# Will this change to a Trainium2 kernel pass its check?

The kernel runs 3 model parts in a row (pe, gru, lumina) on the 8 cores of one Trainium2 chip. It is written with Tile and Bass and kept as a source tree under src/, which a build step joins into one file. The check builds it, runs it in the instruction-level simulator with the race detector on, and compares the outputs with a reference. The source before the change passes.

## The change

~~~diff
--- a/src/common/results.py
+++ b/src/common/results.py
@@ -5,9 +5,10 @@
         self.name, self.pieces = name, []
         self.buf = k.nc.dram_tensor(f"rows_{name}", [CORES, rows, width], BF)
         self.got = k.tc.alloc_semaphore(f"got_{name}")
-    def send(self, k, at, n, src, ready):
+    def send(self, k, at, n, src, *ready):
         key = f"{self.name}_{at}"
-        k.pool.after(*ready)
+        for line, mark in ready:
+            k.pool.after(line, mark)
         k.x.send(key, self.buf[:, at : at + n, :], src, repeat="R p f -> S R p f")
         self.pieces.append(key)
     def arrived(self, k, line):
--- a/src/common/softmax.py
+++ b/src/common/softmax.py
@@ -26,8 +26,8 @@
     for i in range(count):
         inst = nc.tensor.matmul(ps[:, i * P : (i + 1) * P], lhsT=m[:, i : i + 1], rhs=k.sb.k_minus[:, :], start=True, stop=True)
     ring.written[u] = k.pe.mark(inst)
-    k.act.after(k.pe, ring.written[u])
-    ring.read[u] = (k.act, k.act.mark(nc.scalar.copy(q_row, ps)))
+    k.dve.after(k.pe, ring.written[u])
+    ring.read[u] = (k.dve, k.dve.mark(nc.vector.tensor_copy(q_row, ps)))
     return ring.read[u][1]
 def score_unit(k, ring, q, keys, n, scale, probs, probs_free):
     nc = k.nc
--- a/src/lumina/attention.py
+++ b/src/lumina/attention.py
@@ -1,7 +1,8 @@
 from src.common import softmax
 from src.common.names import ACT, AXIS, P
+from src.common.warm import warm
 from src.lumina.config import HEADS, SCALE, TILES, TOKENS
-BANKS_MAX, BANK_ROWS, BANKS_SCORE, BANKS_OUT = (3, 4, 5), (6, 7), (0, 1, 2), (3, 4, 5)
+BANKS_MAX, BANK_ROWS, BANKS_SCORE, BANKS_OUT, BANK_SPARE = (3, 4, 5), (6,), (0, 1, 2), (3, 4, 5), 7
 def run(k, turns, v):
     nc, sb = k.nc, k.sb
     maxima, rows, probs, done = {}, {}, {}, {}
@@ -13,12 +14,13 @@
             inst = nc.tensor.matmul(ps[:, t * TOKENS : (t + 1) * TOKENS], lhsT=sb.l_qa[:, h, t * P : (t + 1) * P], rhs=sb.l_ka[:, h], start=True, stop=True)
         k.dve.after(k.pe, k.pe.mark(inst))
         maxima[h] = k.dve.mark(nc.vector.reduce_max(out=sb.l_m2[:, 2 * h : 2 * h + 2], in_=ps.rearrange("p (t n) -> p t n", t=TILES), axis=AXIS.X))
+    warm(k, BANK_SPARE, 3)
     ring = softmax.Pass(BANK_ROWS)
     for h in range(HEADS):
         rows[h] = softmax.max_rows(k, sb.l_m2[:, 2 * h : 2 * h + 2], maxima[h], TILES, ring, sb.l_qa[64:65, h])
     for h in range(HEADS):
         ps = sb.bank(BANKS_SCORE[h])
-        k.pe.after(k.act, rows[h])
+        k.pe.after(k.dve, rows[h])
         for t in range(TILES):
             inst = nc.tensor.matmul(ps[:, t * TOKENS : (t + 1) * TOKENS], lhsT=sb.l_ka[:, h, t * P : (t + 1) * P], rhs=sb.l_qa[:, h], start=True, stop=True)
         k.act.after(k.pe, k.pe.mark(inst))
@@ -27,6 +29,7 @@
         k.pe.after(k.dve, maxima[h])
         for t in range(TILES):
             done[h] = softmax.value_unit(k, sb.bank(BANKS_OUT[h])[:, 0:TOKENS], sb.l_va[:, t, h], sb.l_PT[:, h, t], probs[h], t == 0, t == TILES - 1)
+    warm(k, BANK_SPARE, 8)
     mixed = {}
     for group in ((0, 1), (2,)):
         slot = group[0] // 2
--- a/src/lumina/enter.py
+++ b/src/lumina/enter.py
@@ -12,7 +12,7 @@
     copier.after(k.pe, k.pe.mark(inst))
     copy = k.nc.scalar.copy if copier is k.act else k.nc.vector.tensor_copy
     return copier.mark(copy(out.rearrange("p c t -> p (c t)"), ps))
-def norm_and_send(k, g, rows_mark, behind):
+def norm_and_send(k, g, rows_mark):
     nc, sb = k.nc, k.sb
     y = sb.g_y1[0:32, 1]
     k.dve.after(k.act, rows_mark)
@@ -31,17 +31,15 @@
     k.pe.after(k.dve, g.tails[6])
     x = turn(k, y, (k.act, rows_mark), BANK_X, sb.l_xT[:, :, :], k.act)
     k.pool.after(k.dve, turn(k, sb.l_n[0:32, :], (k.dve, n), BANK_N, sb.l_nT[:, :, :], k.dve))
-    k.x.gather("nall", sb.l_nall[:, :, :, :].rearrange("p r c t -> p r (c t)"), sb.l_nT[:, :, :].rearrange("p c t -> p (c t)"), (k.pool, behind))
+    k.x.gather("nall", sb.l_nall[:, :, :, :].rearrange("p r c t -> p r (c t)"), sb.l_nT[:, :, :].rearrange("p c t -> p (c t)"), (k.pool, "mod"))
     return x
 def load_angles(k):
     batch = Batch(k.tc, "l_angles")
     k.pool.after(k.pe, k.down_done)
     load.angles(k, batch)
     return batch
-def tables(k, batch, free):
+def tables(k, batch):
     sb = k.sb
-    for line, mark in free:
-        k.pe.after(line, mark)
     batch.done(k.pool)
     angles = rope.Tables(sb.l_angx, BANK_ANGLES)
     angles.add(k, [(sb.l_angn[:, i], out[:, :].rearrange("p (c s b) -> p s c b", s=2, b=16)) for i, out in enumerate((sb.l_cosT, sb.l_sinT))])
--- a/src/lumina/layer.py
+++ b/src/lumina/layer.py
@@ -9,18 +9,12 @@
     k.x.arrived(k.sp, "nall")
     for key, out, in_ in load.mlp_weights(k):
         k.stream.push(key, out, in_, [(k.pe, k.down_done)])
-class Beside:
+class Angles:
     def __init__(self, k):
-        self.k, self.batch, self.angles = k, enter.load_angles(k), None
-    def turn_angles(self, first):
-        self.angles = enter.tables(self.k, self.batch, first)
-        self.k.pe.after(self.k.act, self.angles)
-    def calls(self, first):
-        free = []
-        return [lambda: free.extend(first()), lambda: self.turn_angles(free)]
-def heads(k, early, angles, x, y1):
-    sb = k.sb
-    y1.send(k, 0, 64, sb.g_y1[0:64, 0], (k.act, early()))
+        self.batch, self.mark = enter.load_angles(k), None
+    def make(self, k):
+        self.mark = enter.tables(k, self.batch)
+def heads(k, angles):
     ones = enter.blank(k)
     warm(k, BANK_SPARE, 8)
     h = enter.spread(k, mod.gains(k))
--- a/src/lumina/mlp.py
+++ b/src/lumina/mlp.py
@@ -1,7 +1,7 @@
 from src.common.names import ACT, P
 from src.lumina import mod, reduce
 from src.lumina.config import GATE_M, HC, KC, OWN, TOKENS
-BANKS_GATE, BANKS_UP, BANKS_DOWN, BANK_SUM, BANK_ROWS = (0, 2), (1, 6), (3, 4, 5, 7), 0, 1
+BANKS_GATE, BANKS_UP, BANKS_DOWN, BANK_SUM, BANKS_ROWS = (0, 2), (1, 6), (3, 4, 5, 7), 0, (1, 2)
 def hidden(k):
     nc, sb = k.nc, k.sb
     silu, hid = {}, {}
@@ -43,10 +43,15 @@
     k.dve.chain(nc.vector.tensor_mul(sb.l_c2[:, :, :], ff, gate))
     k.dve.after(k.dve, x2_mark)
     y = k.dve.mark(nc.vector.tensor_add(sb.l_y[:, :, :], sb.l_c2[:, :, :], sb.l_x2[:, :, :]))
-    ps = sb.bank_bf(BANK_ROWS, 2)[0:32]
+    low, high = (sb.bank_bf(b)[0:32] for b in BANKS_ROWS)
     k.pe.after(k.dve, y)
     for c in range(KC):
-        inst = nc.tensor.transpose(ps[:, c * P : (c + 1) * P], sb.l_y[:, c], sb.k_ident[:, :])
-    k.act.after(k.pe, k.pe.mark(inst))
-    return k.act.mark(nc.scalar.copy(sb.l_yn[:, :], ps[:, 0 : KC * P]))
+        inst = nc.tensor.transpose((low, high)[c // 6][:, (c % 6) * P : (c % 6 + 1) * P], sb.l_y[:, c], sb.k_ident[:, :])
+    turned, half = k.pe.mark(inst), KC * P // 2
+    k.act.after(k.pe, turned)
+    k.dve.after(k.pe, turned)
+    return (
+        (k.act, k.act.mark(nc.scalar.copy(sb.l_yn[:, 0:half], low[:, 0:half]))),
+        (k.dve, k.dve.mark(nc.vector.tensor_copy(sb.l_yn[:, half : 2 * half], high[:, 0:half]))),
+    )
 
--- a/src/lumina/mod.py
+++ b/src/lumina/mod.py
@@ -28,7 +28,9 @@
     for j in blocks:
         inst = chunk(k, j, silu)
     return k.pe.mark(inst)
-def send(k, mark):
+def send(k, mark, past):
+    for line, m in past:
+        k.pool.after(line, m)
     nc, sb = k.nc, k.sb
     k.dve.after(k.pe, mark)
     k.pool.after(k.dve, read := k.dve.mark(nc.vector.tensor_add(sb.l_modown[:, :], sb.bank(BANK)[:, 0:9], vectors.col(k, "lumina_b_mod", 0, 9))))
--- a/src/lumina/plan.py
+++ b/src/lumina/plan.py
@@ -22,10 +22,10 @@
     ("l_c0", 3872, (P, 12), F32, "start", "gru"),
     ("l_n", L0, (P, 768), BF, "l_in", "l_in"),
     ("l_nT", L0 + 1536, (P, 6, 32), BF, "l_in", "l_in"),
-    ("l_nall", L0 + 2304, (P, 8, 6, 32), BF, "gru_out", "l_in"),
+    ("l_nall", L0 + 7680, (P, 8, 6, 32), BF, "up", "l_in"),
     ("l_xT", L1, (P, 6, 32), BF, "l_in", "l_wo"),
-    ("l_angx", W0 + 84480, (P, 8, 2, 32, 2), BF, "gru", "gru"),
-    ("l_angn", W0 + 86528, (P, 2, 2, 32), BF, "gru", "gru"),
+    ("l_angx", W0 + 84480, (P, 8, 2, 32, 2), BF, "gru", "l_in"),
+    ("l_angn", W0 + 86528, (P, 2, 2, 32), BF, "gru", "l_in"),
     ("l_cosT", W0 + 86784, (P, 256), BF, "gru", "l_qkv"),
     ("l_sinT", W0 + 87296, (P, 256), BF, "gru", "l_qkv"),
     ("l_recv", V0, (P, 8, 384), BF, "l_in", "l_down"),
@@ -59,7 +59,7 @@
     ("l_yn", V0 + 30464, (32, 1536), BF, "l_down", "end"),
 )
 HEADS_USE = (
-    "k_mats", "k_eps", "k_minus", "v_cols", "pe_y0", "g_w_o", "g_hC", "g_b_o", "g_y1", "l_mod", "l_g1", "l_g2", "l_nall", "l_hT", "l_cosT", "l_sinT",
+    "k_mats", "k_eps", "k_minus", "v_cols", "l_mod", "l_g1", "l_g2", "l_nall", "l_hT", "l_cosT", "l_sinT",
     "l_sq", "l_rs", "l_ln", "l_qg", "l_t1", "l_t2", "l_qa", "l_ka", "l_va", "l_PT", "l_lnr", "l_rl", "l_m2", "l_mix", "l_send", "l_recv", "l_w_qkv",
     "l_w_o", "l_w_gate", "l_w_up", "l_w_down",
 )
--- a/src/pe/attention.py
+++ b/src/pe/attention.py
@@ -4,7 +4,7 @@
 PIECES = ((0, 640), (640, 640))
 BANKS_MAX, BANKS_SCORE, BANKS_OUT = (0, 2), (4, 5), (6, 7)
 JOBS = [(j, h) for j in range(len(CHUNKS)) for h in range(2)]
-LEAD = 3
+LEAD = 1
 LATER = (1, 3)
 class State:
     def __init__(self):
@@ -29,7 +29,7 @@
     _, _, t0, n, _, _ = CHUNKS[j]
     probs = (sb.pe_PT0, sb.pe_PT1)[h]
     if t == 0:
-        k.pe.after(k.act, s.rows[job])
+        k.pe.after(k.dve, s.rows[job])
     free = (k.pe, s.weighed.get((j - 1, h, t)))
     s.scored[job, t] = softmax.score_unit(k, s.score_ring, sb.pe_qa[:, h, t0 : t0 + n], sb.pe_ka[:, h, t * P : (t + 1) * P], n, SCALE, probs[:, t, 0:n], free)
 def value(k, s, job, t):
--- a/src/pe/first.py
+++ b/src/pe/first.py
@@ -2,7 +2,7 @@
 from src.pe import norm, project
 from src.pe.config import CHUNKS, TILES, by_block
 PRODUCTS = {5: 0, 9: 1, 11: 2}
-ANGLES = {5: 0, 8: 1, 10: 2}
+ANGLES = {6: 0, 8: 1, 10: 2}
 ROTATE = {9: 0, 11: 1, 13: 2}
 IDLE = {2: 10, 3: 3, 4: 3, 5: 3, 10: 2}
 def blank(k):
--- a/src/pe/layer.py
+++ b/src/pe/layer.py
@@ -56,7 +56,7 @@
             warm(k, 6, 4)
     h2 = output.run(k, x_mark, s, idle)
     tables.use(k, tables.GELU)
-    act, x2_mark = mlp.up(k, h2, (mod.BANK, mod.send(k, k.mod)))
+    act, x2_mark = mlp.up(k, h2, (mod.BANK, mod.send(k, k.mod, h2)))
     tables.use(k, tables.GATES)
     for line in (k.act, k.dve):
         k.x.departed(line, k.x.sent)
--- a/src/pe/plan.py
+++ b/src/pe/plan.py
@@ -41,6 +41,6 @@
     ("pe_rstd", A0 + 17920, (P, 2, 160), F32, "wo", "wo"),
     ("pe_hid", A0 + 29184, (P, 32, 160), BF, "up", "down"),
     ("pe_y0", A0 + 19200, (P, 8, 160), BF, "down", "gru_out"),
-    ("pe_y0n", A0 + 21760, (P, 2, 1024), BF, "down", "gru"),
+    ("pe_y0n", A0 + 21760, (P, 2, 1024), BF, "down", "gru_out"),
 )
 
--- a/src/schedule.py
+++ b/src/schedule.py
@@ -15,20 +15,20 @@
     y0, y1, y2 = Rows(k, "y0", 160, 1024), Rows(k, "y1", 96, 768), Rows(k, "y2", 32, 1536)
     with trunk(k, "trunk"):
         y, entry = pe.run(k)
-        beside = lumina.Beside(k)
-        def rows_of_y0():
-            wide, narrow = mlp.rows(k, y)
-            y0.send(k, 0, 128, sb.pe_y0n[:, 0], (k.act, wide))
-            y0.send(k, 128, 32, sb.pe_y0n[0:32, 1], (k.dve, narrow))
-            return (k.act, wide), (k.dve, narrow)
-        g, late, early = gru.run(k, entry, beside.calls(rows_of_y0))
-        x = enter.norm_and_send(k, g, late, y0.pieces[-1])
+        angles = lumina.Angles(k)
+        g, late, early = gru.run(k, entry)
+        x = enter.norm_and_send(k, g, late)
+        wide, narrow = mlp.rows(k, y)
+        y0.send(k, 0, 128, sb.pe_y0n[:, 0], (k.act, wide))
+        y0.send(k, 128, 32, sb.pe_y0n[0:32, 1], (k.dve, narrow))
         y1.send(k, 64, 32, sb.g_y1[0:32, 1], (k.act, late))
+        y1.send(k, 0, 64, sb.g_y1[0:64, 0], (k.act, early()))
+        angles.make(k)
+    with passage(k, "heads", plan.HEADS_USE, (y0, y1)):
+        lumina.prefetch_late(k)
+        lumina.heads(k, angles.mark)
+        y1.arrived(k, k.sp)
         y0.arrived(k, k.sp)
-    with passage(k, "heads", plan.HEADS_USE, (y1,)):
-        lumina.prefetch_late(k)
-        lumina.heads(k, early, beside.angles, x, y1)
-        y1.arrived(k, k.sp)
     y1.store(k, k.outs[1], 6, 0)
     with passage(k, "middle", plan.MIDDLE_USE):
         x2 = lumina.middle(k, x)
@@ -36,7 +36,7 @@
     y0.store(k, k.outs[0], 10, 0)
     with passage(k, "tail", plan.TAIL_USE, (y2,)):
         rows = mlp_of_lumina.run(k, x2, sent)
-        y2.send(k, 0, 32, sb.l_yn[:, :], (k.act, rows))
+        y2.send(k, 0, 32, sb.l_yn[:, :], *rows)
         k.x.departed(k.pool, k.x.sent)
         y2.arrived(k, k.sp)
     y2.store(k, k.outs[2], 2, 0)
~~~

## Review

The printed change moves memory in src/lumina/plan.py, reorders src/schedule.py and shifts work between engines. Which tiles and byte ranges does src/lumina/plan.py hold, and for which stages do they live?

~~~text
$ cat -n src/lumina/plan.py | sed -n '1,80p'
1	from src.common.names import BF, F32, P
2	from src.pe.plan import A0
3	W0 = 68608
4	V0 = 4096
5	L0, L1 = A0, A0 + 29184 + 18048
6	ROWS = (
7	    ("l_w_qkv", W0, (P, 12, 576), BF, "down", "l_qkv"),
8	    ("l_w_o", W0 + 13824, (P, 2, 1536), BF, "down", "l_wo"),
9	    ("l_w_mod0", A0 + 29184, (P, 12, 640), BF, "wo", "wo"),
10	    ("l_w_mod3", A0 + 44544, (P, 12, 128), BF, "wo", "wo"),
11	    ("l_w_mod1", 4096, (P, 12, 256), BF, "att", "wo"),
12	    ("l_w_mod2", A0 + 20736, (P, 12, 128), BF, "wo", "wo"),
13	    ("l_w_gate", W0 + 47616, (P, 12, 512), BF, "gru", "l_ff"),
14	    ("l_w_up", W0 + 59904, (P, 12, 512), BF, "gru", "l_ff"),
15	    ("l_w_down", W0 + 72192, (P, 4, 1536), BF, "gru", "l_down"),
16	    ("l_silu", 3264, (P, 12), BF, "start", "wo"),
17	    ("l_modown", 3296, (P, 9), F32, "start", "gru"),
18	    ("l_mod", 3360, (P, 8, 9), F32, "start", "end"),
19	    ("l_g1", 3648, (P, 12), F32, "start", "end"),
20	    ("l_g2", 3712, (P, 12), F32, "start", "end"),
21	    ("l_th", 3776, (P, 12), F32, "start", "gru"),
22	    ("l_c0", 3872, (P, 12), F32, "start", "gru"),
23	    ("l_n", L0, (P, 768), BF, "l_in", "l_in"),
24	    ("l_nT", L0 + 1536, (P, 6, 32), BF, "l_in", "l_in"),
25	    ("l_nall", L0 + 2304, (P, 8, 6, 32), BF, "gru_out", "l_in"),
26	    ("l_xT", L1, (P, 6, 32), BF, "l_in", "l_wo"),
27	    ("l_angx", W0 + 84480, (P, 8, 2, 32, 2), BF, "gru", "gru"),
28	    ("l_angn", W0 + 86528, (P, 2, 2, 32), BF, "gru", "gru"),
29	    ("l_cosT", W0 + 86784, (P, 256), BF, "gru", "l_qkv"),
30	    ("l_sinT", W0 + 87296, (P, 256), BF, "gru", "l_qkv"),
31	    ("l_recv", V0, (P, 8, 384), BF, "l_in", "l_down"),
32	    ("l_h2all", V0 + 6144, (P, 8, 12, 32), BF, "l_in", "l_ff"),
33	    ("l_hT", V0 + 12288, (P, 12, 256), BF, "l_in", "l_qkv"),
34	    ("l_sq", V0 + 18432, (P, 3, 256), BF, "l_qkv", "l_qkv"),
35	    ("l_rs", V0 + 19968, (P, 3, 256), F32, "l_qkv", "l_qkv"),
36	    ("l_ln", V0 + 23040, (P, 3, 256), F32, "l_qkv", "l_qkv"),
37	    ("l_qg", V0 + 26112, (P, 3, 256), BF, "l_qkv", "l_qkv"),
38	    ("l_t1", V0 + 27648, (P, 3, 256), BF, "l_qkv", "l_qkv"),
39	    ("l_t2", V0 + 29184, (P, 3, 256), BF, "l_qkv", "l_qkv"),
40	    ("l_qa", V0 + 30720, (P, 3, 256), BF, "l_in", "l_att"),
41	    ("l_ka", V0 + 32256, (P, 3, 256), BF, "l_in", "l_att"),
42	    ("l_va", V0 + 33792, (P, 2, 3, 128), BF, "l_in", "l_att"),
43	    ("l_PT", V0 + 35328, (P, 3, 2, 256), BF, "l_att", "l_att"),
44	    ("l_lnr", V0 + 38400, (P, 2, 256), F32, "l_att", "l_att"),
45	    ("l_rl", V0 + 40448, (P, 2, 256), F32, "l_att", "l_att"),
46	    ("l_m2", V0 + 42496, (P, 6), BF, "l_att", "l_att"),
47	    ("l_mix", V0 + 42528, (P, 2, 256), BF, "l_att", "l_wo"),
48	    ("l_send", V0 + 43552, (P, 8, 12, 32), BF, "l_wo", "l_down"),
49	    ("l_x2", V0 + 18432, (P, 12, 32), F32, "l_wo", "l_down"),
50	    ("l_x2b", V0 + 19968, (P, 12, 32), BF, "l_wo", "l_wo"),
51	    ("l_c", V0 + 20736, (P, 12, 32), F32, "l_wo", "l_wo"),
52	    ("l_sq2", V0 + 22272, (P, 12, 32), BF, "l_wo", "l_wo"),
53	    ("l_rstd", V0 + 23040, (P, 2, 32), F32, "l_wo", "l_wo"),
54	    ("l_h2", V0 + 23296, (P, 12, 32), BF, "l_wo", "l_wo"),
55	    ("l_hid", V0 + 24064, (P, 4, 256), BF, "l_ff", "l_down"),
56	    ("l_sg", V0 + 26112, (P, 2, 256), F32, "l_ff", "l_ff"),
57	    ("l_c2", V0 + 28160, (P, 12, 32), F32, "l_down", "l_down"),
58	    ("l_y", V0 + 29696, (P, 12, 32), BF, "l_down", "end"),
59	    ("l_yn", V0 + 30464, (32, 1536), BF, "l_down", "end"),
60	)
61	HEADS_USE = (
62	    "k_mats", "k_eps", "k_minus", "v_cols", "pe_y0", "g_w_o", "g_hC", "g_b_o", "g_y1", "l_mod", "l_g1", "l_g2", "l_nall", "l_hT", "l_cosT", "l_sinT",
63	    "l_sq", "l_rs", "l_ln", "l_qg", "l_t1", "l_t2", "l_qa", "l_ka", "l_va", "l_PT", "l_lnr", "l_rl", "l_m2", "l_mix", "l_send", "l_recv", "l_w_qkv",
64	    "l_w_o", "l_w_gate", "l_w_up", "l_w_down",
65	)
66	MIDDLE_USE = ("k_mats", "k_eps", "l_mod", "l_g2", "l_recv", "l_x2", "l_xT", "l_x2b", "l_c", "l_sq2", "l_rstd", "l_h2", "l_h2all")
67	TAIL_USE = (
68	    "k_mats", "l_mod", "l_recv", "l_x2", "l_h2all", "l_w_gate", "l_w_up", "l_w_down", "l_sg", "l_hid", "l_send", "l_c2", "l_y", "l_yn",
69	)
~~~

The lines list each tile with offset, shape, type, first and last stage: l_nall moves to L0 + 7680, where L0 equals A0, and holds 8 x 6 x 32 two-byte values, 3072 bytes per partition, so it ends at A0 + 10752. Which trunk tiles in src/pe/plan.py lie in A0 + 7680 to A0 + 10752?

~~~text
$ cat -n src/pe/plan.py | sed -n '1,60p'
1	from src.common.names import BF, F32, P
2	W_QKV, W_O, W_UP, W_DN, A0 = 4096, 10240, 26624, 92160, 157696
3	X_TILES = W_DN + 45056
4	DN_HEAD = 16
5	ROWS = (
6	    ("w_qkv", W_QKV, (P, 3, 8, P), BF, "start", "qkv"),
7	    ("w_o", W_O, (P, 8, 1024), BF, "start", "wo"),
8	    ("w_up", W_UP, (P, 8, 8, 512), BF, "start", "up"),
9	    ("w_dn", W_DN, (P, DN_HEAD, 1024), BF, "start", "down"),
10	    ("w_dn_tail", W_DN + DN_HEAD * 2048, (P, 32 - DN_HEAD, 1024), BF, "att", "down"),
11	    ("pe_x", X_TILES, (P, 10, 1024), BF, "start", "qkv"),
12	    ("pe_hT", A0, (P, 8, 1280), BF, "start", "qkv"),
13	    ("pe_hn", W_DN + 32768, (P, 4, 1024), BF, "start", "qkv"),
14	    ("pe_qb", A0 + 24576, (P, 2, 512), BF, "start", "qkv"),
15	    ("pe_t1", A0 + 26624, (P, 2, 512), BF, "start", "qkv"),
16	    ("pe_t2", W_DN + 40960, (P, 2, 512), BF, "start", "qkv"),
17	    ("pe_cvb", A0 + 28672, (P, P), F32, "start", "qkv"),
18	    ("pe_qa", A0 + 29184, (P, 2, 1280), BF, "start", "att"),
19	    ("pe_ka", A0 + 34304, (P, 2, 1280), BF, "start", "att"),
20	    ("pe_va", A0 + 39424, (P, 10, 256), BF, "start", "att"),
21	    ("pe_cosT", A0 + 44544, (P, 1280), BF, "start", "qkv"),
22	    ("pe_sinT", A0 + 47104, (P, 1280), BF, "start", "qkv"),
23	    ("pe_mixall", A0 + 49664, (P, 8, 160), BF, "start", "wo"),
24	    ("v_bqkv", A0 + 53504, (1, 3, P), BF, "start", "qkv"),
25	    ("pe_angn", A0 + 52224, (P, 2, 10, 32), BF, "start", "qkv"),
26	    ("pe_angx", W_DN + 43008, (P, 8, 2, 32, 2), BF, "start", "qkv"),
27	    ("pe_PT0", A0, (P, 10, 512), BF, "att", "att"),
28	    ("pe_PT1", A0 + 10240, (P, 10, 512), BF, "att", "att"),
29	    ("pe_m2", A0 + 20480, (P, 2, 4, 2), F32, "att", "att"),
30	    ("pe_m1", A0 + 20608, (P, 2, 4), BF, "att", "att"),
31	    ("pe_ln", A0 + 20672, (P, 512), F32, "att", "att"),
32	    ("pe_rl", A0 + 22720, (P, 512), F32, "att", "att"),
33	    ("pe_mix", A0 + 24768, (P, 8, 160), BF, "att", "wo"),
34	    ("pe_xo", A0 + 44544, (P, 2, 1024), BF, "att", "att"),
35	    ("pe_xT", A0 + 52224, (P, 8, 160), BF, "att", "wo"),
36	    ("pe_x2", A0, (P, 8, 160), F32, "wo", "down"),
37	    ("pe_x2b", A0 + 5120, (P, 8, 160), BF, "wo", "wo"),
38	    ("pe_c", A0 + 7680, (P, 8, 160), F32, "wo", "wo"),
39	    ("pe_sq", A0 + 12800, (P, 8, 160), BF, "wo", "wo"),
40	    ("pe_h2", A0 + 15360, (P, 8, 160), BF, "wo", "up"),
41	    ("pe_rstd", A0 + 17920, (P, 2, 160), F32, "wo", "wo"),
42	    ("pe_hid", A0 + 29184, (P, 32, 160), BF, "up", "down"),
43	    ("pe_y0", A0 + 19200, (P, 8, 160), BF, "down", "gru_out"),
44	    ("pe_y0n", A0 + 21760, (P, 2, 1024), BF, "down", "gru"),
45	)
~~~

The change puts l_nall at A0 + 7680 with first stage up instead of gru_out. Which files make up src/?

~~~text
$ wc -l src/*
    1 src/NAME
  206 src/build.py
   34 src/common/arena.py
   30 src/common/consts.py
   26 src/common/exchange.py
   29 src/common/lines.py
    7 src/common/names.py
   43 src/common/norm.py
   23 src/common/results.py
   40 src/common/rope.py
   14 src/common/sections.py
   49 src/common/softmax.py
   23 src/common/stream.py
    6 src/common/tables.py
   57 src/common/vectors.py
    4 src/common/warm.py
    5 src/gru/config.py
   30 src/gru/layer.py
   18 src/gru/load.py
   21 src/gru/output.py
   23 src/gru/plan.py
   27 src/gru/state.py
   98 src/gru/steps.py
   44 src/lumina/attention.py
   10 src/lumina/config.py
   64 src/lumina/enter.py
   32 src/lumina/layer.py
   22 src/lumina/load.py
   51 src/lumina/mlp.py
   41 src/lumina/mod.py
   45 src/lumina/output.py
   69 src/lumina/plan.py
   62 src/lumina/project.py
   19 src/lumina/reduce.py
   35 src/main.py
   84 src/pe/attention.py
   13 src/pe/config.py
   46 src/pe/first.py
   66 src/pe/layer.py
   32 src/pe/load.py
   61 src/pe/mlp.py
   42 src/pe/norm.py
   49 src/pe/output.py
   45 src/pe/plan.py
   82 src/pe/project.py
   42 src/schedule.py
 1870 total
~~~

The plans show that l_nall shares A0 + 7680 to A0 + 10752 with pe_c, whose bytes run from A0 + 7680 to A0 + 12800 in stage wo. A peer can write l_nall remotely, so how does src/common/exchange.py gate a gather, and what does its last argument guarantee?

~~~text
$ cat -n src/common/exchange.py | sed -n '1,26p'
1	class Exchange:
2	    def __init__(self, tc, nc):
3	        self.tc, self.nc = tc, nc
4	        self.left, self.sent = tc.alloc_semaphore("exchange_left"), 0
5	        self.came = {}
6	    def send(self, key, dst, src, behind=None, **pattern):
7	        if behind:
8	            self.arrived(*behind)
9	        sem = self.tc.alloc_semaphore(f"came_{key}")
10	        self.nc.gpsimd.remote_dma_broadcast_einops(dst, src, sem, self.left, **pattern)
11	        self.sent += self.nc.gpsimd.remote_dma_broadcast_local_sem_inc
12	        self.came[key] = (sem, 16)
13	        return self.sent
14	    def gather(self, key, dst, src, behind=None):
15	        return self.send(key, dst, src, behind, repeat="R p f -> S p R f")
16	    def scatter(self, key, dst, src, behind=None):
17	        return self.send(key, dst, src, behind, rearrange="R p S f -> S p R f")
18	    def arrived(self, line, key):
19	        sem, value = self.came[key]
20	        if line.seen.get(key, 0) < value:
21	            line.e.wait_ge(sem, value)
22	            line.seen[key] = value
23	    def departed(self, line, sent):
24	        if line.seen.get("left", 0) < sent:
25	            line.e.wait_ge(self.left, sent)
26	            line.seen["left"] = sent
~~~

Exchange.arrived makes a line wait until the key's semaphore reaches 16, unless that line has already waited for it. The lists name trunk tiles and three passages, while src/schedule.py now hands both y0 and y1 to the heads passage. How do the trunk and the passages of src/common/sections.py bound the tiles in Tile's eyes?

~~~text
$ cat -n src/common/sections.py | sed -n '1,14p'
1	from contextlib import contextmanager
2	def trunk(k, name):
3	    return k.tc.tile_critical(name=name)
4	@contextmanager
5	def passage(k, name, uses, rows=()):
6	    fin = k.tc.alloc_semaphore(f"fin_{name}")
7	    lines = (k.pe, k.act, k.dve, k.pool, k.sp)
8	    done = {(fin, len(lines)): k.sb.whole(uses)}
9	    done |= {(r.got, 1): [r.buf[:, :, :]] for r in rows}
10	    with k.tc.tile_critical(name=name, done=done):
11	        yield
12	        for line in lines:
13	            line.after(line, line.n)
14	            line.e.nop().then_inc(fin, 1)
~~~

Each of the passage's five lines increments fin at its end, and the tiles it uses are done when fin reaches 5; y0 now joins the heads passage. The new gating argument of the nall gather is the key mod. What do enter.norm_and_send, enter.load_angles and enter.tables read, write and wait for in src/lumina/enter.py, and on which banks?

~~~text
$ cat -n src/lumina/enter.py | sed -n '1,64p'
1	from src.common import consts, norm, rope
2	from src.common.lines import Batch
3	from src.common.names import ALU, P
4	from src.lumina import load, mod
5	from src.lumina.config import EPS, KC, SHIFT_A, XC
6	BANK_X, BANK_N, BANK_ANGLES = 5, 6, 7
7	def turn(k, rows, mark, bank, out, copier):
8	    ps = k.sb.bank_bf(bank)[:, 0 : XC * 32]
9	    k.pe.after(*mark)
10	    for c in range(XC):
11	        inst = k.nc.tensor.transpose(ps[:, c * 32 : (c + 1) * 32], rows[:, c * P : (c + 1) * P], k.sb.k_ident[0:32, 0:32])
12	    copier.after(k.pe, k.pe.mark(inst))
13	    copy = k.nc.scalar.copy if copier is k.act else k.nc.vector.tensor_copy
14	    return copier.mark(copy(out.rearrange("p c t -> p (c t)"), ps))
15	def norm_and_send(k, g, rows_mark, behind):
16	    nc, sb = k.nc, k.sb
17	    y = sb.g_y1[0:32, 1]
18	    k.dve.after(k.act, rows_mark)
19	    for i in range(2):
20	        inst = nc.vector.bn_stats(sb.v_st[0:32, 0, i], y[:, 384 * i : 384 * i + 384])
21	    k.dve.chain(inst)
22	    stats = k.dve.mark(nc.vector.bn_aggr(sb.v_mv[0:32, 0], sb.v_st[0:32, 0].rearrange("p a b -> p (a b)")))
23	    rs = sb.v_rs[0:32, 0:1]
24	    k.pool.after(k.dve, stats)
25	    k.pool.chain(nc.gpsimd.tensor_scalar_add(rs, sb.v_mv[0:32, 0, 1:2], EPS))
26	    root = k.pool.mark(consts.inverse_root(k, rs, 1, 32))
27	    k.dve.after(k.pool, root)
28	    k.dve.after(k.dve, stats)
29	    n = k.dve.mark(nc.vector.tensor_scalar(out=sb.l_n[0:32, :], in0=y, scalar1=sb.v_mv[0:32, 0, 0:1], scalar2=rs, op0=ALU.subtract, op1=ALU.mult))
30	    k.pe.after(k.act, g.heads[6])
31	    k.pe.after(k.dve, g.tails[6])
32	    x = turn(k, y, (k.act, rows_mark), BANK_X, sb.l_xT[:, :, :], k.act)
33	    k.pool.after(k.dve, turn(k, sb.l_n[0:32, :], (k.dve, n), BANK_N, sb.l_nT[:, :, :], k.dve))
34	    k.x.gather("nall", sb.l_nall[:, :, :, :].rearrange("p r c t -> p r (c t)"), sb.l_nT[:, :, :].rearrange("p c t -> p (c t)"), (k.pool, behind))
35	    return x
36	def load_angles(k):
37	    batch = Batch(k.tc, "l_angles")
38	    k.pool.after(k.pe, k.down_done)
39	    load.angles(k, batch)
40	    return batch
41	def tables(k, batch, free):
42	    sb = k.sb
43	    for line, mark in free:
44	        k.pe.after(line, mark)
45	    batch.done(k.pool)
46	    angles = rope.Tables(sb.l_angx, BANK_ANGLES)
47	    angles.add(k, [(sb.l_angn[:, i], out[:, :].rearrange("p (c s b) -> p s c b", s=2, b=16)) for i, out in enumerate((sb.l_cosT, sb.l_sinT))])
48	    return angles.copied
49	def blank(k):
50	    nc, sb = k.nc, k.sb
51	    nc.vector.memset(sb.l_qa[64:128, :, :], 0.0)
52	    nc.vector.memset(sb.l_ka[64:128, :, :], 1.0)
53	    return k.dve.mark(nc.vector.memset(sb.l_va[:, :, :, :], 1.0))
54	def spread(k, gains):
55	    sb, marks = k.sb, []
56	    k.act.after(k.dve, gains)
57	    k.dve.after(k.dve, gains)
58	    for line in (k.dve, k.act):
59	        k.x.arrived(line, "nall")
60	    for c in range(KC):
61	        dst = sb.l_hT[:, c].rearrange("p (r t) -> p r t", t=32)
62	        line = (k.dve, k.act)[c % 2]
63	        marks.append((line, norm.affine(k, line, dst, sb.l_nall[:, :, c % XC], sb.l_g1[:, c : c + 1], mod.vector(k, SHIFT_A, c))))
64	    return marks
~~~

The stages put pe_y0 and pe_y0n next to the gru stages, and mlp.rows now runs after enter.norm_and_send. Which banks, waits and engines does mlp.rows in src/pe/mlp.py use?

~~~text
$ cat -n src/pe/mlp.py | sed -n '1,61p'
1	from src.common import vectors
2	from src.common.names import ACT, ALU, P
3	from src.pe.config import HIDDEN, KC, OWN
4	from src.pe.plan import DN_HEAD
5	HC = HIDDEN // P
6	BANKS = (0, 1, 2, 3, 6, 7, 4, 5)
7	BANKS_ROWS = (4, 7)
8	def up(k, ready, busy):
9	    nc, sb = k.nc, k.sb
10	    act = {}
11	    for line, mark in ready:
12	        k.pe.after(line, mark)
13	    for j in range(HC):
14	        ps = sb.bank(BANKS[j % 8])[:, 0:OWN]
15	        if j % 4 == 0:
16	            k.stream.wait(k.pe, f"w_up{j // 4}")
17	        k.pe.after(k.act, act.get(j - 8))
18	        k.pe.after(k.dve, busy[1] if BANKS[j % 8] == busy[0] else None)
19	        for c in range(KC):
20	            inst = nc.tensor.matmul(ps, lhsT=sb.w_up[:, j // 4, c, (j % 4) * P : (j % 4 + 1) * P], rhs=sb.pe_h2[:, c], start=(c == 0), stop=(c == KC - 1))
21	        k.act.after(k.pe, k.pe.mark(inst))
22	        act[j] = k.act.mark(nc.scalar.activation(out=sb.pe_hid[:, j], in_=ps, func=ACT.Gelu_apprx_tanh, bias=vectors.col(k, "pe_b_up", j), scale=1.0))
23	        if j % 4 == 3:
24	            k.up_done[j // 4] = k.pe.n
25	    bias = sb.v_bdls[:, :].unsqueeze(2).broadcast_to([P, KC, OWN])
26	    k.dve.after(*ready[0])
27	    return act, k.dve.mark(nc.vector.tensor_tensor(out=sb.pe_x2[:, :, :], in0=sb.pe_x2[:, :, :], in1=bias, op=ALU.add))
28	def down(k, act, x2_mark, follow):
29	    nc, sb = k.nc, k.sb
30	    y = {}
31	    for m in range(KC):
32	        ps = sb.bank(BANKS[m % 4])[:, 0:OWN]
33	        k.pe.after(k.act, act[24 + m % 4])
34	        k.pe.after(k.dve, y.get(m - 4))
35	        for j in range(HC):
36	            if m == 0:
37	                k.pe.after(k.act, act[j])
38	                if j % 4 == 0:
39	                    k.stream.wait(k.pe, f"w_dn{j // 4}")
40	            w = sb.w_dn[:, j] if j < DN_HEAD else sb.w_dn_tail[:, j - DN_HEAD]
41	            inst = nc.tensor.matmul(ps, lhsT=w[:, m * P : (m + 1) * P], rhs=sb.pe_hid[:, j], start=(j == 0), stop=(j == HC - 1))
42	        k.dve.after(k.pe, k.pe.mark(inst))
43	        k.dve.after(k.dve, x2_mark)
44	        y[m] = k.dve.mark(
45	            nc.vector.scalar_tensor_tensor(out=sb.pe_y0[:, m], in0=ps, scalar=vectors.col(k, "pe_ls_m", m), in1=sb.pe_x2[:, m], op0=ALU.mult, op1=ALU.add)
46	        )
47	        follow(m, y[m])
48	    k.down_done = k.pe.n
49	    return y
50	def rows(k, y):
51	    nc, sb = k.nc, k.sb
52	    a, b = sb.bank_bf(BANKS_ROWS[0]), sb.bank_bf(BANKS_ROWS[1])[0:32]
53	    for m in range(KC):
54	        k.pe.after(k.dve, y[m])
55	        nc.tensor.transpose(a[:, m * P : (m + 1) * P], sb.pe_y0[:, m, 0:P], sb.k_ident[:, :])
56	        inst = nc.tensor.transpose(b[:, m * P : (m + 1) * P], sb.pe_y0[:, m, P:OWN], sb.k_ident[:, :])
57	    turned = k.pe.mark(inst)
58	    k.act.after(k.pe, turned)
59	    k.dve.after(k.pe, turned)
60	    wide = k.act.mark(nc.scalar.copy(sb.pe_y0n[:, 0], a))
61	    return wide, k.dve.mark(nc.vector.tensor_copy(sb.pe_y0n[0:32, 1], b))
~~~

The mod gather now carries the marks of h2 as its gate. How do mod.send and the readers of the mod gather in src/lumina/mod.py order themselves?

~~~text
$ cat -n src/lumina/mod.py | sed -n '1,41p'
1	from src.common import vectors
2	from src.common.names import ACT, P
3	from src.lumina.config import GAIN_A, GAIN_M, KC
4	BANK = 7
5	def vector(k, which, c=0, count=1):
6	    at = KC * which + c
7	    return k.sb.l_mod[:, :, :].rearrange("p r j -> p (r j)")[:, at : at + count]
8	def condition(k, cols):
9	    nc, sb = k.nc, k.sb
10	    cond = vectors.col(k, "lumina_cond", 0, KC)
11	    k.act.after(*cols)
12	    k.pool.after(*cols)
13	    k.pool.after(k.act, k.act.mark(nc.scalar.activation(out=sb.l_th[:, :], in_=cond, func=ACT.Tanh, scale=0.5)))
14	    k.pool.chain(nc.gpsimd.tensor_mul(sb.l_c0[:, :], sb.l_th[:, :], cond))
15	    k.pool.chain(nc.gpsimd.tensor_add(sb.l_c0[:, :], sb.l_c0[:, :], cond))
16	    return k.pool.mark(nc.gpsimd.tensor_scalar_mul(sb.l_silu[:, :], sb.l_c0[:, :], 0.5))
17	def chunk(k, j, silu):
18	    nc, sb = k.nc, k.sb
19	    w, key, at = {5: (sb.l_w_mod2, "l_mod2", 0), 6: (sb.l_w_mod1, "l_mod0", 0), 7: (sb.l_w_mod1, "l_mod0", 1), 8: (sb.l_w_mod3, "l_mod3", 0)}.get(
20	        j, (sb.l_w_mod0, "l_mod1", j)
21	    )
22	    k.pe.after(k.pool, silu)
23	    k.stream.wait(k.pe, key)
24	    for c in range(KC):
25	        inst = nc.tensor.matmul(sb.bank(BANK)[:, j : j + 1], lhsT=w[:, c, at * P : (at + 1) * P], rhs=sb.l_silu[:, c : c + 1], start=(c == 0), stop=(c == KC - 1))
26	    return inst
27	def columns(k, silu, blocks):
28	    for j in blocks:
29	        inst = chunk(k, j, silu)
30	    return k.pe.mark(inst)
31	def send(k, mark):
32	    nc, sb = k.nc, k.sb
33	    k.dve.after(k.pe, mark)
34	    k.pool.after(k.dve, read := k.dve.mark(nc.vector.tensor_add(sb.l_modown[:, :], sb.bank(BANK)[:, 0:9], vectors.col(k, "lumina_b_mod", 0, 9))))
35	    k.x.gather("mod", sb.l_mod[:, :, :], sb.l_modown[:, :])
36	    return read
37	def gains(k):
38	    nc, sb = k.nc, k.sb
39	    k.x.arrived(k.dve, "mod")
40	    nc.vector.tensor_scalar_add(sb.l_g1[:, :], vector(k, GAIN_A, 0, KC), 1.0)
41	    return k.dve.mark(nc.vector.tensor_scalar_add(sb.l_g2[:, :], vector(k, GAIN_M, 0, KC), 1.0))
~~~

The changed line of src/pe/layer.py passes h2, the result of output.run, to mod.send. The bytes of pe_c from A0 + 7680 to A0 + 10752 lie in stage wo under the new place of l_nall. How does src/pe/output.py use pe_c, and what does its run return as h2?

~~~text
$ cat -n src/pe/output.py | sed -n '1,49p'
1	from src.common import norm, vectors
2	from src.common.names import ALU, P
3	from src.pe.config import EPS, KC, OWN, WIDTH
4	BANKS = (0, 1, 2, 3)
5	BANKS_NORM = (4, 5)
6	def own_transposed(k, batch, banks, free):
7	    nc, sb = k.nc, k.sb
8	    batch.done(k.pe)
9	    for half in range(2):
10	        ps = sb.bank_bf(banks[half])[:, 0 : 4 * OWN].rearrange("p (k t) -> p k t", k=4)
11	        k.pe.after(*free[half])
12	        for i in range(4):
13	            c = 4 * half + i
14	            nc.tensor.transpose(ps[:, i, 0:P], sb.pe_xo[:, 0, c * P : (c + 1) * P], sb.k_ident[:, :])
15	            inst = nc.tensor.transpose(ps[:, i, P:OWN], sb.pe_xo[0:32, 1, c * P : (c + 1) * P], sb.k_ident[0:32, 0:32])
16	        k.dve.after(k.pe, k.pe.mark(inst))
17	        mark = k.dve.mark(nc.vector.tensor_copy(sb.pe_xT[:, 4 * half : 4 * half + 4], ps))
18	    return mark
19	def run(k, x_mark, attention, idle):
20	    nc, sb = k.nc, k.sb
21	    bias = sb.v_bols[:, :].unsqueeze(2).broadcast_to([P, KC, OWN])
22	    k.dve.after(k.dve, x_mark)
23	    k.dve.after(k.pool, k.cols)
24	    for h in range(2):
25	        k.dve.after(k.pe, attention.weighed[2, h, 9])
26	    added = k.dve.mark(nc.vector.tensor_tensor(out=sb.pe_x2[:, :, :], in0=sb.pe_xT[:, :, :], in1=bias, op=ALU.add))
27	    for j in range(3):
28	        k.x.arrived(k.pe, f"mix{j}")
29	    for i in range(2):
30	        k.stream.wait(k.pe, f"w_o{i}")
31	    k.pe.after(k.dve, x_mark)
32	    read, parts = {}, []
33	    for m in range(KC):
34	        ps = sb.bank(BANKS[m % 4])[:, 0:OWN]
35	        k.pe.after(k.dve, read.get(m - 4))
36	        for r in range(KC):
37	            inst = nc.tensor.matmul(ps, lhsT=sb.w_o[:, r, m * P : (m + 1) * P], rhs=sb.pe_mixall[:, r], start=(r == 0), stop=(r == KC - 1))
38	        k.dve.after(k.pe, k.pe.mark(inst))
39	        k.dve.after(k.dve, added)
40	        read[m] = k.dve.mark(
41	            nc.vector.scalar_tensor_tensor(out=sb.pe_x2[:, m], in0=ps, scalar=vectors.col(k, "pe_ls_a", m), in1=sb.pe_x2[:, m], op0=ALU.mult, op1=ALU.add)
42	        )
43	        k.act.after(k.dve, read[m])
44	        parts.append((sb.pe_x2b[:, m], k.act, k.act.mark(nc.scalar.copy(sb.pe_x2b[:, m], sb.pe_x2[:, m]))))
45	    k.wo_done = k.pe.n
46	    return norm.feature_norm(
47	        k, sb.pe_x2[:, :, :], read[KC - 1], parts, sb.pe_c[:, :, :], sb.pe_sq[:, :, :], sb.pe_rstd[:, 1], sb.pe_rstd[:, 0], KC, OWN, WIDTH,
48	        sb.k_eps[:, 0:1], BANKS_NORM, sb.pe_h2[:, :, :], lambda i: vectors.col(k, "pe_g_m", i), lambda i: vectors.col(k, "pe_b_m", i), idle,
49	    )
~~~

The old gate of the nall gather was the arrival of y0 rows, the new one is mod, which waits for h2 of src/pe/output.py line 46. Open hazards: pe_c against l_nall, and bank 7 of mlp.rows against tables. Which accesses of pe_c do the marks of feature_norm in src/common/norm.py cover?

~~~text
$ cat -n src/common/norm.py | sed -n '1,43p'
1	from src.common.names import ACT, ALU, P
2	def affine(k, line, out, x, scale, shift):
3	    if line is k.act:
4	        return line.mark(k.nc.scalar.activation(out=out, in_=x, func=ACT.Identity, scale=scale, bias=shift))
5	    return line.mark(k.nc.vector.tensor_scalar(out=out, in0=x, scalar1=scale, scalar2=shift, op0=ALU.mult, op1=ALU.add))
6	def sums(k, parts, bank, n):
7	    ps = k.sb.bank(bank)[:, 0:n]
8	    for i, (part, line, mark) in enumerate(parts):
9	        k.pe.after(line, mark)
10	        inst = k.nc.tensor.matmul(ps, lhsT=k.sb.k_ones[:, :], rhs=part, start=(i == 0), stop=(i == len(parts) - 1))
11	    return k.pe.mark(inst)
12	def root(k, bank, n, mark, width, eps, ln, rstd):
13	    nc = k.nc
14	    k.act.after(k.pe, mark)
15	    m = k.act.mark(nc.scalar.activation(out=ln, in_=k.sb.bank(bank)[:, 0:n], func=ACT.Ln, scale=1.0 / width, bias=eps))
16	    k.act.after(k.act, m)
17	    m = k.act.mark(nc.scalar.activation(out=rstd, in_=ln, func=ACT.Exp, scale=-0.5))
18	    return m
19	def feature_norm(k, x, x_mark, parts, c, sq, ln, rstd, chunks, n, width, eps, banks, out, gain, bias, idle=None):
20	    nc, sb = k.nc, k.sb
21	    total = sums(k, parts, banks[0], n)
22	    mean = sb.bank(banks[0])[:, 0:n].unsqueeze(1).broadcast_to([P, chunks, n])
23	    k.dve.after(k.pe, total)
24	    k.dve.after(k.dve, x_mark)
25	    centred = k.dve.mark(nc.vector.scalar_tensor_tensor(out=c, in0=mean, scalar=-1.0 / width, in1=x, op0=ALU.mult, op1=ALU.add))
26	    if idle:
27	        idle(0)
28	    k.act.after(k.dve, centred)
29	    half = chunks // 2
30	    squares = []
31	    for a, b in ((0, half), (half, chunks)):
32	        m = k.act.mark(nc.scalar.activation(out=sq[:, a:b], in_=c[:, a:b], func=ACT.Square))
33	        squares += [(sq[:, i], k.act, m) for i in range(a, b)]
34	    total = sums(k, squares, banks[1], n)
35	    if idle:
36	        idle(1)
37	    m = root(k, banks[1], n, total, width, eps, ln, rstd)
38	    k.dve.after(k.act, m)
39	    k.dve.after(k.dve, centred)
40	    m = k.dve.chain(nc.vector.tensor_mul(c, c, rstd.unsqueeze(1).broadcast_to([P, chunks, n])))
41	    k.act.after(k.dve, m)
42	    marks = [(line, affine(k, line, out[:, i], c[:, i], gain(i), bias(i))) for i, line in ((i, (k.dve, k.act)[i % 2]) for i in range(chunks))]
43	    return marks[-2:]
~~~

The change drops lines 43 and 44 of src/lumina/enter.py, the calls of k.pe.after for the copies of mlp.rows, whose second bank is 7, like that of the tables. Which engine writes and which copies the bank in src/common/rope.py, with what waits?

~~~text
$ cat -n src/common/rope.py | sed -n '1,40p'
1	from src.common.names import ALU, P
2	class Tables:
3	    def __init__(self, wide, bank):
4	        self.wide, self.bank, self.turned, self.copied = wide, bank, 0, 0
5	    def add(self, k, jobs):
6	        nc, sb = k.nc, k.sb
7	        k.pool.after(k.pe, self.turned)
8	        for i, (angles, _) in enumerate(jobs):
9	            n = angles.shape[1]
10	            for h in range(2):
11	                src = angles.unsqueeze(3).broadcast_to([P, n, 32, 2])
12	                spread = k.pool.mark(nc.gpsimd.tensor_copy(self.wide[:, 4 * i : 4 * i + n, h], src))
13	        k.pe.after(k.pool, spread)
14	        k.pe.after(k.act, self.copied)
15	        ps = sb.bank_bf(self.bank)
16	        for i, (angles, _) in enumerate(jobs):
17	            for t in range(angles.shape[1]):
18	                src = self.wide[:, 4 * i + t].rearrange("p h i two -> p (h i two)")
19	                inst = nc.tensor.transpose(ps[:, (4 * i + t) * P : (4 * i + t + 1) * P], src, sb.k_ident[:, :])
20	        self.turned = k.pe.mark(inst)
21	        k.act.after(k.pe, self.turned)
22	        for i, (angles, out) in enumerate(jobs):
23	            cols = ps[:, 4 * i * P : (4 * i + angles.shape[1]) * P]
24	            self.copied = k.act.mark(nc.scalar.copy(out, cols.rearrange("p (t c b) -> p t c b", c=8, b=16)))
25	class Turn:
26	    turned = sin = done = None
27	def rotate(k, raw, raw_mark, n, cos, sin, bank, bank_free, t1, t2, outs):
28	    nc, sb, r = k.nc, k.sb, Turn()
29	    ps = sb.bank(bank)[:, 0:n]
30	    k.pe.after(*raw_mark)
31	    k.pe.after(*bank_free)
32	    r.turned = k.pe.mark(nc.tensor.matmul(ps, lhsT=sb.k_turn[:, :], rhs=raw, start=True, stop=True))
33	    k.dve.after(*raw_mark)
34	    nc.vector.tensor_mul(t1, raw, cos)
35	    k.dve.after(k.pe, r.turned)
36	    r.sin = k.dve.chain(nc.vector.tensor_mul(t2, ps, sin))
37	    for rows, dst in outs:
38	        inst = nc.vector.tensor_tensor(out=dst, in0=t1[rows], in1=t2[rows], op=ALU.add)
39	    r.done = k.dve.mark(inst)
40	    return r
~~~

The Beside class with its PE wait for the angle copies is removed, and heads now takes only the mark. What does heads in src/lumina/layer.py do with the angles mark?

~~~text
$ cat -n src/lumina/layer.py | sed -n '1,32p'
1	from src.common import tables
2	from src.common.warm import warm
3	from src.lumina import attention, enter, load, mlp, mod, output, project
4	BANK_SPARE = 7
5	def prefetch_early(k):
6	    for key, out, in_ in load.projection_weights(k):
7	        k.stream.push(key, out, in_, [(k.pe, k.up_done[7])])
8	def prefetch_late(k):
9	    k.x.arrived(k.sp, "nall")
10	    for key, out, in_ in load.mlp_weights(k):
11	        k.stream.push(key, out, in_, [(k.pe, k.down_done)])
12	class Beside:
13	    def __init__(self, k):
14	        self.k, self.batch, self.angles = k, enter.load_angles(k), None
15	    def turn_angles(self, first):
16	        self.angles = enter.tables(self.k, self.batch, first)
17	        self.k.pe.after(self.k.act, self.angles)
18	    def calls(self, first):
19	        free = []
20	        return [lambda: free.extend(first()), lambda: self.turn_angles(free)]
21	def heads(k, early, angles, x, y1):
22	    sb = k.sb
23	    y1.send(k, 0, 64, sb.g_y1[0:64, 0], (k.act, early()))
24	    ones = enter.blank(k)
25	    warm(k, BANK_SPARE, 8)
26	    h = enter.spread(k, mod.gains(k))
27	    turns, v = project.run(k, h, angles, ones)
28	    return output.partials(k, attention.run(k, turns, v))
29	def middle(k, x):
30	    x2 = output.finish(k, x)
31	    tables.use(k, tables.SILU)
32	    return x2
~~~

Line 17 of src/lumina/layer.py, a PE wait for the ACT copies of bank 7, is removed, and line 25 warms bank 7 in heads. The trunk's end lies between, without a done argument. Whether the section boundary orders the warm of heads behind the trunk's ACT copy is open: its lines are not shown. Does the changed kernel pass?

## Verdict

1. l_nall now takes A0 + 7680 to A0 + 10752 from stage up. Before, the y0 arrival gated peers' writes; now mod does. src/pe/output.py lines 46 to 49 and src/common/norm.py lines 25 to 43 show that the last DVE and ACT marks of pe_c form h2. mod.send puts k.pool behind both before gathering, and came_mod reaches 16 likely only with all eight senders.
2. tables loses its call of k.pe.after for narrow on bank 7.
3. The l_yn halves each carry a mark; k.pool waits for both. Banks 1 and 2 being free rests on unread lines of src/lumina/mlp.py: likely.
4. Weightiest: warm on bank 7 in heads (src/lumina/layer.py line 25) precedes project.run, which takes the angles mark. Whether the warm is ordered behind the trunk's ACT copy is open, but it is likely ordered.

Forecast: passes.

## The check

~~~text
tile_stack_pe_gru_lumina.py: 44 modules, 1712 lines
Relative error of output 0 in the simulator: 2.944e-03
Relative error of output 1 in the simulator: 3.911e-03
Relative error of output 2 in the simulator: 4.379e-03
1 passed
~~~

## What the pass rests on

The check passed, so all outputs agree and no race was reported, which does not say which guard carries it. The new wait on past in mod.send is the one the change added for the moved l_nall. Does the race detector object when that loop alone is taken away?

In mod.send the loop over past makes k.pool wait for the last DVE and ACT marks of h2 before the mod gather. The mod arrival in turn is what releases a peer's nall gather into l_nall, which now overlies pe_c at A0 + 7680. Without the loop the mark named read still covers DVE, being later on the same engine, but nothing puts the ACT affine reads of pe_c ahead of the gather. A peer's write of l_nall should then be unordered with those ACT reads and give a RaceCondition.

~~~diff
--- a/src/lumina/mod.py
+++ b/src/lumina/mod.py
@@ -29,8 +29,6 @@
         inst = chunk(k, j, silu)
     return k.pe.mark(inst)
 def send(k, mark, past):
-    for line, m in past:
-        k.pool.after(line, m)
     nc, sb = k.nc, k.sb
     k.dve.after(k.pe, mark)
     k.pool.after(k.dve, read := k.dve.mark(nc.vector.tensor_add(sb.l_modown[:, :], sb.bank(BANK)[:, 0:9], vectors.col(k, "lumina_b_mod", 0, 9))))
~~~

Data race: the race detector likely reports a RaceCondition between the ACT activation that reads pe_c for h2 and a peer's nall write into l_nall, on the bytes from A0 + 7680.

~~~text
tile_stack_pe_gru_lumina.py: 44 modules, 1710 lines
E   concourse.bass_interp.WorkerRaceCondition: Worker process crashed during simulation: 1 (exit code 1), 3 (exit code 1), 4 (exit code 1), 5 (exit code 1), 6 (exit code 1), 7 (exit code 1), 8 (exit code 1)
E   Worker 1 raised bass_rust.RaceCondition: Multi-core race on timed_kernel/l_nall_190: prior op issued by core 0, current op issued by core 1 (detected on core 0)
E   WRITE(timed_kernel/l_nall_190) without proper synchronization with prior op READ(timed_kernel/pe_c_148) which is core 0 Activation instruction #120, but this WRITE is only synchronized with core 0 Activation instructions through #119.
E   Prior Instruction I-1786 : ACT Activation wait:S[line_dve]>=118 out=[dt.bfloat16@timed_kernel/pe_h2_150_set+160:[[1280, 128], [1, 160]]] in=[dt.float32@timed_kernel/pe_c_148_set+160:[[1280, 128], [1, 160]], dt.float32@timed_kernel/v_cols_106_set+25:[[128, 128], [1, 1]], dt.float32@timed_kernel/v_cols_106_set+17:[[128, 128], [1, 1]], 0] func=ActivationFunctionType.Identity  update:S[line_act]++1 layer=timed_kernel
E   Current Instruction I-3446 :  PL RemoteDMABroadcastHostgenTriggerAnt wait:S[came_mod]>=16 out=[dt.bfloat16@timed_kernel/l_nall_190_set:[[1536, 128], [1, 1536]]] in=[dt.bfloat16@timed_kernel/l_nT_189_set:[[192, 128], [1, 192]]] contiguous_bytes=384 remote_sem=138 remote_sem_name=came_nall local_sem_update=SyncUpdate(sync_type='semaphore', id=112, ant_name='exchange_left', update_mode='sem-add-imm', update_value=16, update_reg=None) src_stride_d=0 src_stride_i=262144 src_stride_j=0 dst_stride_s=384 dst_stride_i=262144 dst_stride_j=0 dim_i=128 dim_j=1 dst_shared=False cce=0 cce_dtype=0 replica_group_size=8 port_peer_only=False  layer=timed_kernel
E   Prior READ AP: PhysicalAccessPattern(ap=[[1280, 128], [1, 160]], offset=160, dtype=dt.float32, dynamic_ap_info=None, memref='timed_kernel/pe_c_148', memsetref='timed_kernel/pe_c_148_set', shape_register=None, bass_ap=None)
E   Current WRITE AP: PhysicalAccessPattern(ap=[[1536, 128], [1, 192]], offset=192, dtype=dt.bfloat16, dynamic_ap_info=None, memref='timed_kernel/l_nall_190', memsetref='timed_kernel/l_nall_190_set', shape_register=None, bass_ap=None)
E   Shadow view of prior READ:905
E   Shadow view of current WRITE:1973
E   Prior Instruction Traceback:
E     File "test_sim_stack_pe_gru_lumina.py", line 1161, in test_tile_stack_pe_gru_lumina
E       _rtest()
E     File "test_sim_stack_pe_gru_lumina.py", line 867, in test_tile_stack_pe_gru_lumina
E       _ret = tile_stack_pe_gru_lumina_kernel(tc, ins, outs)
E     File "src/main.py:35, in tile_stack_pe_gru_lumina_kernel
E       schedule__run(k)
E     File "src/schedule.py:12, in schedule__run
E       schedule__stages(k)
E     File "src/schedule.py:17, in schedule__stages
E       y, entry = pe_layer__run(k)
E     File "src/pe/layer.py:57, in pe_layer__run
E       h2 = pe_output__run(k, x_mark, s, idle)
E     File "src/pe/output.py:46, in pe_output__run
E       return common_norm__feature_norm(
E     File "src/common/norm.py:42, in common_norm__feature_norm
E       marks = [(line, common_norm__affine(k, line, out[:, i], c[:, i], gain(i), bias(i))) for i, line in ((i, (k.dve, k.act)[i % 2]) for i in range(chunks))]
E     File "src/common/norm.py:4, in common_norm__affine
E       return line.mark(k.nc.scalar.activation(out=out, in_=x, func=common_names__ACT.Identity, scale=scale, bias=shift))
E   Current Instruction Traceback:
E     File "test_sim_stack_pe_gru_lumina.py", line 1161, in test_tile_stack_pe_gru_lumina
E       _rtest()
E     File "test_sim_stack_pe_gru_lumina.py", line 867, in test_tile_stack_pe_gru_lumina
E       _ret = tile_stack_pe_gru_lumina_kernel(tc, ins, outs)
E     File "src/main.py:35, in tile_stack_pe_gru_lumina_kernel
E       schedule__run(k)
E     File "src/schedule.py:12, in schedule__run
E       schedule__stages(k)
E     File "src/schedule.py:20, in schedule__stages
E       x = lumina_enter__norm_and_send(k, g, late)
E     File "src/lumina/enter.py:34, in lumina_enter__norm_and_send
...
E       self.nc.gpsimd.remote_dma_broadcast_einops(dst, src, sem, self.left, **pattern)
E     File "concourse/bass.py", line 830, in remote_dma_broadcast_einops
E   (The other workers' errors are in this exception's `raised`, and on stderr.)
1 failed
~~~

## Why

The moved l_nall shares bytes with pe_c, and peers write it remotely. In src/lumina/mod.py, mod.send makes the pool line wait for the last DVE and ACT marks of h2 before it gathers mod; the nall gather of src/lumina/enter.py follows a pool wait for came_mod to reach 16. With the loop over past removed, the run ended in a RaceCondition: core 1's write of l_nall was synchronized with core 0's Activation instructions only through #119, while #120 read pe_c. The runs do not isolate the other parts of the change, such as bank 7.

In both passing versions, nall waited for a key (y0_128 before, mod after) that each core sent only after waits covering its last accesses to the pe tiles under l_nall; without the loop over past, it raced.

Read before the verdict: src/lumina/plan.py:1-80, src/pe/plan.py:1-60, src/common/exchange.py:1-26, src/common/sections.py:1-14, src/lumina/enter.py:1-64, src/pe/mlp.py:1-61, src/lumina/mod.py:1-41, src/pe/output.py:1-49, src/common/norm.py:1-43, src/common/rope.py:1-40, src/lumina/layer.py:1-32.
